# Will this change to a Trainium2 kernel pass its check?

The kernel runs 3 model parts in a row (starcoder3, gmlpb, pe) on the 8 cores of one Trainium2 chip. It is written with Tile and Bass and kept as a source tree under src/, which a build step joins into one file. The check builds it, runs it in the instruction-level simulator with the race detector on, and compares the outputs with a reference. The source before the change passes.

## The change

~~~diff
--- a/src/gmlp/order.py
+++ b/src/gmlp/order.py
@@ -4,10 +4,10 @@
 from src.star.order import fill
 def run(s):
     ring, big = s.banks.ring(1, 2), s.banks.ring(3, 4)
-    x, ready = s.y0[:64, :512], s.m["y0", 0]
+    x, ready = s.y0[:64, :512], list(s.m["y0", 0])
     for b in (0, 1):
         enter.norm_in(s, b, x, ready)
-        fill(s, 2 if b else 5)
+        fill(s, 2 if b else 3)
         enter.turn(s, b, ring)
         enter.project(s, b, big)
         if b == 0:
@@ -23,12 +23,11 @@
         if b == 0:
             plan.load_win1(s, (3,), s.m["gate"])
             plan.load_rest1(s)
-            down.pull(s, 0, 4, 1)
         fill(s, 2)
         out = (s.gX, s.y1)[b]
         ready = [gate.leave(s, b, ring, x, out)]
         if b == 0:
-            down.own(s, 0, 4, 1)
+            down.own(s, 0, 64, 80, s.down_ring, s.act)
             down.send_rows(s, 0)
             s.sp.wait(win0_over, (s.pe, s.pe.n))
             eplan.load(s, ("w_k",), None)
--- a/src/gmlp/pos.py
+++ b/src/gmlp/pos.py
@@ -9,7 +9,7 @@
             last = pe.e.transpose(half(ps)[:, r * 128 : (r + 1) * 128], s.wpos_raw[:, p, r * 128 : (r + 1) * 128], s.c["ident"])
         done = pe.mark(last)
         reads.append(done)
-        clock.wait(done, s.m["residual_sent"], s.m["h_read"])
+        clock.wait(done, s.m["residual_sent"], s.m["h_read"], s.m["folded", 0])
         out, src = s.posT[b][:, :, p * 128 : (p + 1) * 128], half(ps)[:, :512].rearrange("p (r q) -> p r q", r=4)
         mark = clock.mark(clock.e.copy(out, src) if clock is s.act else clock.e.tensor_copy(out, src))
         ring.give(i, mark)
--- a/src/pe/order.py
+++ b/src/pe/order.py
@@ -10,11 +10,12 @@
     enter.own_columns(s, s.pid["pool"])
     plan.store_y1(s)
     enter.normalise(s, [B(i) for i in (1, 2, 3, 4)])
-    down.pull(s, 1, 0, 5)
+    down.pull(s)
     big, small = B(1, 2), B(3, 4)
     for n in ("w_k", "w_q", "w_v"):
         qkv.evacuate(s, n, qkv.block(s, n, big), big, small)
     qkv.turn_v(s, small)
+    down.send(s, 3)
     sr, tr, mr = B(1, 2), B(3, 4), B(5)
     for u in range(9):
         if u < 6:
@@ -29,20 +30,21 @@
     attend.send(s)
     fill(s, 99)
     s.m["down_over"] = [(s.pe, s.pe.n)]
-    down.own(s, 1, 0, 5)
+    down.own_pulled(s)
     down.send_rows(s, 1)
-    for j in (3, 4, 5):
-        down.send_group2(s, j, s.m["emixall"])
     for t in range(3):
         out.tile(s, t, B(1, 2))
     out.send_stats(s)
-    down.own_block(s, 3, B(0), s.act)
-    down.own_block(s, 4, B(5), s.act)
+    down.send(s, 4)
+    down.own(s, 3, 0, 80, B(0), s.act)
     out.normalise(s, B(3))
-    down.own_block(s, 5, B(0), s.act)
+    down.send(s, 5, after=s.m["eh2"])
+    down.own(s, 4, 0, 80, B(0), s.act)
     down.send_rows(s, 2)
     mlp.up(s, B(1, 2, 3))
     out.send_residual(s)
     mlp.down(s, B(4, 5, 6, 7))
+    down.own(s, 5, 0, 80, B(0), s.act)
+    down.send_rows(s, 3)
     mlp.own(s, B(1, 2))
 
--- a/src/schedule.py
+++ b/src/schedule.py
@@ -50,7 +50,7 @@
 def finish(s, done):
     s.pool.wait(*s.exchange.last, *s.exchange.reads)
     s.pool.mark(s.pool.e.nop())
-    shown = {"all2": s.all2, "out1": s.out1, **{("all0", g): t for g, t in enumerate(s.all0)}}
+    shown = {"all2": s.all2, "out1": s.out1, **{("all0", r): t for r, t in enumerate(s.all0)}}
     for key, t in shown.items():
         count, n = s.m[key]
         done[count.sem, n] = [t[:, :]]
@@ -59,9 +59,9 @@
         done[e.sem, e.n] = []
     done[s.act.sem, s.act.n] = rest + [b[:] for b in s.arena.banks]
 def store(nc, s, outs):
-    for g, (f, n) in enumerate(down.GROUPS):
-        nc.sync.dma_start(out=outs[0][:, f * 512 : (f + n) * 512], in_=s.all0[g][:, :])
-        if g == 0:
+    for r, (f, n) in enumerate(down.ROWS):
+        nc.sync.dma_start(out=outs[0][:, f * 512 : (f + n) * 512], in_=s.all0[r][:, :])
+        if r == 0:
             nc.sync.dma_start(out=outs[1], in_=s.out1[:, :])
     nc.sync.dma_start(out=outs[2], in_=s.all2[:, :])
 
--- a/src/star/down.py
+++ b/src/star/down.py
@@ -3,17 +3,18 @@
 from src.common.plan import region
 from src.star.config import N, CHUNKS, TILES, D
 GROUPS = ((0, 1), (1, 2), (3, 3))
+ROWS = ((0, 1), (1, 2), (3, 2), (5, 1))
 def place(s):
     s.wd = region(s, "B").take("wd", [128, 6, D])
     e = region(s, "E")
     one = e.take("part1", [128, TILES, 1024])
     s.bd80 = region(s, "E").take("bd80", [80, D])
     s.part = [region(s, "E", 10240).take("part0", [128, TILES, 512]), one, e.take("part2", [128, TILES, 1536])]
-    at = 25600
-    s.red = [region(s, "E", at).take("red0", [80, 512]), region(s, "E", at + 1024).take("red1", [80, 1024])]
+    s.red = region(s, "E", 25600).take("red", [80, 1024])
+    s.got0 = region(s, "G", s.xown_byte).take("got0", [80, 8, 512])
+    s.got = region(s, "D").take("got", [80, 8, 1536])
     s.y0 = region(s, "C").take("y0", [80, D])
-    s.got = region(s, "D").take("got", [80, 8, 1536])
-    s.all0 = [s.nc.dram_tensor(f"all0_{g}", [640, 512 * n], s.y0.dtype) for g, (_, n) in enumerate(GROUPS)]
+    s.all0 = [s.nc.dram_tensor(f"all0_{r}", [640, 512 * n], s.y0.dtype) for r, (_, n) in enumerate(ROWS)]
 def load(s, after):
     s.m["bd80"] = s.stream.load(s.bd80, s.ins[N + "b_down"].partition_broadcast(80), after)
     s.m["wd"] = s.stream.slices(s.wd, rows(s.ins[N + "w_down"]), 1)
@@ -35,41 +36,45 @@
         pe.wait(s.m["wd"][k])
         last = pe.e.matmul(ps, lhsT=s.hid[:, k, t * 128 : (t + 1) * 128], rhs=s.wd[:, k, j * 512 : (j + 1) * 512], start=k == 0, stop=k == 5)
     done = pe.mark(last)
-    over = (s.m["mixall_read"], s.m.get("x2b"), s.m.get(("part_read", 0)) if g == 2 else None)
+    over = (s.m["mixall_read"], s.m.get("x2b"), s.m["part_sent", 0] if g == 2 else None)
     clock.wait(done, *over)
     out = s.part[g][:, t, at : at + 512]
     mark = clock.mark(clock.e.copy(out, ps) if clock is s.act else clock.e.tensor_copy(out, ps))
     ring.give(b, mark)
     s.m.setdefault(("partial", g), {})[j, t] = mark
-def signal(s, g, t0, n):
-    s.m["ready", g, t0] = s.exchange.signal(f"rdy{g}_{t0}", [m for (_, t), m in s.m["partial", g].items() if t0 <= t < t0 + n])
-def pull(s, g, t0, n):
-    s.pool.wait(*s.m["mixall_read"], *s.m.get("red_free", []))
-    done, read = s.exchange.pull(f"dn{g}_{t0}", s.red[g][16 * t0 : 16 * (t0 + n)], s.part[g][:, t0 : t0 + n], "R (S p) i f -> S (i p) f", s.m["ready", g, t0])
-    s.m.setdefault(("sum", g), []).append(done)
-    s.m.setdefault(("part_read", g), []).append(read)
-def own(s, g, t0, n):
-    f, w = GROUPS[g]
-    p, js = slice(16 * t0, 16 * (t0 + n)), slice(f * 512, (f + w) * 512)
-    s.dve.wait(s.m["sum", g], s.m["x2b"])
+def signal(s):
+    s.m["ready"] = s.exchange.signal("rdy", list(s.m["partial", 1].values()))
+def pull(s):
+    s.m["sum"], s.m["part_read"] = s.exchange.pull("dn1", s.red, s.part[1], "R (S p) i f -> S (i p) f", s.m["ready"])
+def own_pulled(s):
+    s.dve.wait(s.m["sum"], s.m["x2b"])
     x = s.x2s.rearrange("p R f -> p (R f)")
-    mark = s.dve.mark(s.dve.e.tensor_tensor(s.y0[p, js], s.red[g][p], x[p, js], ALU.add))
-    s.m.setdefault(("y0", g), []).append(mark)
-    s.m.setdefault("red_free", []).append(mark)
-def send_group2(s, j, after):
-    at = slice(512 * (j - 3), 512 * (j - 2))
-    marks = [m for (jj, _), m in s.m["partial", 2].items() if jj == j]
-    s.m["got", j] = s.exchange.scatter(f"dn{j}", s.got[:, :, at], s.part[2][:, :, at], "R (S p) i f -> S (i p) R f", [*marks, after])
-def own_block(s, j, ring, clock):
+    mark = s.dve.mark(s.dve.e.tensor_tensor(s.y0[:, 512:1536], s.red, x[:, 512:1536], ALU.add))
+    s.m["y0", 1] = s.m["y0", 2] = mark
+def send(s, j, t0=0, n=TILES, after=None):
+    g = 2 if j else 0
+    at = slice(512 * (j - 3), 512 * (j - 2)) if j else slice(0, 512)
+    got = s.got if j else s.got0
+    marks = [m for (jj, t), m in s.m["partial", g].items() if jj == j and t0 <= t < t0 + n]
+    if (j, t0) == (0, 0):
+        marks.append(s.exchange.signal("free", [s.m["residual_sent"], *s.m["h_read"]]))
+    mark = s.exchange.scatter(f"dn{j}_{t0}", got[16 * t0 : 16 * (t0 + n), :, at], s.part[g][:, t0 : t0 + n, at], "R (S p) i f -> S (i p) R f", [*marks, after])
+    s.m.setdefault(("got", j), []).append(mark)
+    s.m.setdefault(("part_sent", g), []).append(s.exchange.read)
+def own(s, j, first, last, ring, clock):
     js = slice(j * 512, (j + 1) * 512)
-    res = (s.c["ident"][:80, :80], s.x2s.rearrange("p R f -> p (R f)")[:, js], s.m["x2b"])
-    b, ps, mark = fold(s, s.got[:, :, 512 * (j - 3) : 512 * (j - 2)], 80, s.m["got", j], ring, [res])
+    got = s.got[:, :, 512 * (j - 3) : 512 * (j - 2)] if j else s.got0
+    res = (s.c["ident"][:last, :last], s.x2s.rearrange("p R f -> p (R f)")[:last, js], s.m["x2b"])
+    b, ps, mark = fold(s, got, last, s.m["got", j], ring, [res])
     clock.wait(mark)
-    done = clock.mark(clock.e.copy(s.y0[:, js], ps) if clock is s.act else clock.e.tensor_copy(s.y0[:, js], ps))
+    out, src = s.y0[first:last, js], ps[first:last]
+    done = clock.mark(clock.e.copy(out, src) if clock is s.act else clock.e.tensor_copy(out, src))
     ring.give(b, done)
-    s.m.setdefault(("y0", 2), []).append(done)
-def send_rows(s, g):
-    f, w = GROUPS[g]
-    out = s.all0[g][:, :].rearrange("(i s p) f -> s i p f", s=8, p=16)
-    s.m["all0", g] = s.exchange.to_root(f"y0_{g}", lambda rank: out[rank], s.y0[:, f * 512 : (f + w) * 512], s.m["y0", g])
+    s.m["folded", j] = mark
+    s.m["y0", j] = [*s.m.get(("y0", j), []), done]
+def send_rows(s, r):
+    f, w = ROWS[r]
+    out = s.all0[r][:, :].rearrange("(i s p) f -> s i p f", s=8, p=16)
+    ready = [s.m["y0", j] for j in range(f, f + w)]
+    s.m["all0", r] = s.exchange.to_root(f"y0_{r}", lambda rank: out[rank], s.y0[:, f * 512 : (f + w) * 512], ready)
 
--- a/src/star/order.py
+++ b/src/star/order.py
@@ -91,7 +91,7 @@
     for t in range(5):
         for third, _ in enumerate(out.tile(s, t, wo)):
             next(s.attention, None)
-            if t >= 2 and third == 1:
+            if t in (2, 3) and third == 1:
                 norm2.turn(s, t - 2, s.flip_ring)
         norm2.send_stats(s, t)
         if t:
@@ -100,12 +100,14 @@
     attention_over = [(s.pe, s.pe.n), (s.dve, s.dve.n), (s.act, s.act.n), (s.pool, s.pool.n), *s.m["mix_read"]]
     ring = B(2, 3, 4)
     up.block(s, 0, 0, ring)
-    norm2.turn(s, 3, s.flip_ring)
+    norm2.turn(s, 2, s.flip_ring)
     norm2.normalise(s, 4)
     up.block(s, 0, 1, ring)
+    norm2.turn(s, 3, s.flip_ring)
+    up.block(s, 0, 2, ring)
     norm2.turn(s, 4, s.flip_ring)
     down.send_residual(s)
-    for m in range(2, 6):
+    for m in range(3, 6):
         up.block(s, 0, m, ring)
     down.load(s, [s.m["h2", 4], *s.m["mixall_read"], *(s.m["acc", 1, j] for j in range(3)), s.m["vT", 1], s.m["kv_read", 1]])
     gplan.load_first(s, attention_over)
@@ -116,24 +118,23 @@
         if m == 2:
             for t in range(2):
                 down.partial(s, 0, t, s.down_ring, (s.dve, s.act)[t % 2])
-            down.signal(s, 0, 0, 2)
-        if m == 3:
-            down.pull(s, 0, 0, 2)
+            down.send(s, 0, 0, 2)
     up_over = [(s.pe, s.pe.n), (s.act, s.act.n)]
     for t in (2, 3):
         down.partial(s, 0, t, s.down_ring, (s.dve, s.act)[t % 2])
-    down.signal(s, 0, 2, 2)
-    down.pull(s, 0, 2, 2)
-    gplan.load_second(s, up_over, s.m["sum", 0])
+    down.send(s, 0, 2, 2)
+    gplan.load_second(s, up_over, s.m["got", 0])
     eplan.load_early(s, up_over)
-    down.own(s, 0, 0, 4)
     s.bulk = iter([(0, 4)] + [(j, t) for j in range(1, 6) for t in range(5)])
+    fill(s, 1)
+    down.send(s, 0, 4, 1)
+    down.own(s, 0, 0, 64, s.down_ring, s.act)
 def fill(s, n):
     for _ in range(n):
         j, t = next(s.bulk, (None, None))
         if j is None:
             return
         down.partial(s, j, t, s.down_ring, s.act)
-        if (j, t) in ((0, 4), (2, 4)):
-            down.signal(s, *((0, 4, 1) if j == 0 else (1, 0, 5)))
+        if (j, t) == (2, 4):
+            down.signal(s)
 
~~~

## Review

The diff places the new tile got0 in region G at s.xown_byte and moves red to byte 25600 of region E. Which lines of src set xown_byte, and which other tiles are taken from regions G, D and E?

~~~text
$ grep -rnE 'xown_byte|region\(s, "[GDE]"|def region|residual_sent|"h_read"' src
src/pe/plan.py:24:    s.elm = region(s, "E", 28672).take("elm", [48, D])
src/pe/plan.py:28:    g = region(s, "G", 2304, 4864)
src/pe/plan.py:31:    q = region(s, "G", s.xown_byte, s.xown_byte + 4096)
src/pe/plan.py:32:    r = region(s, "G", s.xown_byte + 8192, s.q_byte)
src/schedule.py:31:    g = s.g = region(s, "G")
src/common/plan.py:12:def region(s, span, first=0, last=None):
src/gmlp/pos.py:12:        clock.wait(done, s.m["residual_sent"], s.m["h_read"])
src/gmlp/plan.py:8:    d = region(s, "D")
src/gmlp/plan.py:10:    old = region(s, "G", s.xown_byte)
src/gmlp/plan.py:19:    s.rows_a, s.rows_c = d.take("rows_a", [128, 1024]), region(s, "D", 28672).take("rows_c", [128, 1024])
src/gmlp/plan.py:20:    s.y1 = region(s, "D", 27648).take("y1", [64, 512])
src/star/down.py:8:    e = region(s, "E")
src/star/down.py:10:    s.bd80 = region(s, "E").take("bd80", [80, D])
src/star/down.py:11:    s.part = [region(s, "E", 10240).take("part0", [128, TILES, 512]), one, e.take("part2", [128, TILES, 1536])]
src/star/down.py:13:    s.red = [region(s, "E", at).take("red0", [80, 512]), region(s, "E", at + 1024).take("red1", [80, 1024])]
src/star/down.py:15:    s.got = region(s, "D").take("got", [80, 8, 1536])
src/star/down.py:22:    s.m["residual_sent"] = s.exchange.read
src/star/first.py:7:    f, b, d = region(s, "F"), region(s, "B"), region(s, "D")
src/star/first.py:12:    s.x80 = region(s, "D", 18432).take("x80", [80, D])
src/star/norm2.py:9:    t = region(s, "G", 2304, 2304 + 2560)
src/star/norm2.py:15:    s.h2 = region(s, "D").take("h2", [128, TILES, 8, 3, 128])
src/star/norm2.py:38:    s.m["h_read"] = [*s.m.get("h_read", []), s.exchange.read]
src/star/up.py:7:    q = region(s, "G", s.q_byte)
src/star/attend.py:11:    e = region(s, "E")
src/star/qkv.py:14:    s.x2s = region(s, "G", at).take("x2s", [80, 8, 384])
src/star/out.py:8:    s.xown_byte = g.at_ - g.first
~~~

xown_byte is set at src/star/out.py:8, and src/gmlp/plan.py:10 opens the same region at the same offset as got0 in the diff. What does src/gmlp/plan.py place there, and which waits guard its loads?

~~~text
$ cat -n src/gmlp/plan.py | sed -n '1,70p'
1	from src.common.kit import BF, F32, rows
2	from src.common.plan import region
3	from src.gmlp.config import N
4	def place(s):
5	    f, c, a = region(s, "F"), region(s, "C", 6144), region(s, "A")
6	    s.win = [f.take("win0", [128, 4, 3072]), a.take("win1", [128, 4, 3072])]
7	    s.wout = [c.take("wout0", [128, 12, 512]), a.take("wout1", [128, 12, 512])]
8	    d = region(s, "D")
9	    s.wpos_raw = d.take("wpos_raw", [128, 4, 512])
10	    old = region(s, "G", s.xown_byte)
11	    s.posT = [old.take(f"posT{b}", [128, 4, 512]) for b in (0, 1)]
12	    s.gX = d.take("gX", [64, 512], F32)
13	    s.gxn, s.ghT = d.take("gxn", [64, 512]), d.take("ghT", [128, 4, 64])
14	    s.uv = d.take("uv", [128, 1536])
15	    s.sv, s.mixed = d.take("sv", [128, 4, 192]), d.take("mixed", [128, 4, 192])
16	    s.gate, s.gpT = d.take("gate", [64, 8, 192]), d.take("gpT", [128, 12, 64])
17	    s.gs = [d.take(f"gs{b}", [128, 192]) for b in (0, 1)]
18	    s.bs = [d.take(f"bs{b}", [128, 192]) for b in (0, 1)]
19	    s.rows_a, s.rows_c = d.take("rows_a", [128, 1024]), region(s, "D", 28672).take("rows_c", [128, 1024])
20	    s.y1 = region(s, "D", 27648).take("y1", [64, 512])
21	    s.gsm, s.gtmp = d.take("gsm", [128, 48], F32), d.take("gtmp", [64, 512], F32)
22	    s.bin_rows, s.bout_rows = [s.rows_a, s.rows_c], [s.rows_a[96:97, :512], s.rows_a[96:97, 512:]]
23	def load_first(s, after):
24	    st, ins = s.stream, s.ins
25	    s.m["win", 0] = st.slices(s.win[0], rows(ins[N + "w_in0"]), 1, after)
26	    s.m["wout", 0] = st.slices(s.wout[0], rows(ins[N + "w_out0"]), 6)
27	def _rows(s, out, b):
28	    return [s.stream.load(out[32 * i : 32 * i + 1, :], b[i * 1024 : (i + 1) * 1024].unsqueeze(0)) for i in range(3)]
29	def load_second(s, up_over, quiet):
30	    st, ins = s.stream, s.ins
31	    s.sp.wait(*up_over)
32	    s.m["bin", 0] = _rows(s, s.rows_a, ins[N + "b_in0"])
33	    s.sp.wait(*quiet)
34	    s.m["wpos", 0] = st.load(s.wpos_raw, rows(ins[N + "w_pos0"]))
35	    s.m["bout"] = [st.load(s.bout_rows[b], ins[N + f"b_out{b}"].unsqueeze(0)) for b in (0, 1)]
36	    s.m["gsbs"] = []
37	    for b in (0, 1):
38	        s.m["gsbs"] += [st.load(s.gs[b], ins[N + f"g_s{b}"].partition_broadcast(128)), st.load(s.bs[b], ins[N + f"b_s{b}"].partition_broadcast(128))]
39	    load_win1(s, (0, 1), None)
40	def load_win1(s, ks, after):
41	    s.sp.wait(after)
42	    w = rows(s.ins[N + "w_in1"])
43	    for k in ks:
44	        s.m.setdefault(("win", 1), []).append(s.stream.load(s.win[1][:, k : k + 1], w[:, k : k + 1]))
45	def load_rest1(s):
46	    s.m["bin", 1] = _rows(s, s.rows_c, s.ins[N + "b_in1"])
47	    s.m["wpos", 1] = s.stream.load(s.wpos_raw, rows(s.ins[N + "w_pos1"]), s.m["pos_turned", 0])
48	    s.m["wout", 1] = s.stream.slices(s.wout[1], rows(s.ins[N + "w_out1"]), 6)
~~~

src/gmlp/plan.py:10-11 places posT0 and posT1, both [128, 4, 512], from s.xown_byte, where the diff also starts got0. posT0 writes may then hit rows 64 to 79 of got0. At which point of src/gmlp/order.py, touched by the diff, is posT[b] filled, against the second down.own of column block 0?

~~~text
$ cat -n src/gmlp/order.py | sed -n '1,50p'
1	from src.gmlp import enter, gate, plan, pos
2	from src.pe import plan as eplan
3	from src.star import down
4	from src.star.order import fill
5	def run(s):
6	    ring, big = s.banks.ring(1, 2), s.banks.ring(3, 4)
7	    x, ready = s.y0[:64, :512], s.m["y0", 0]
8	    for b in (0, 1):
9	        enter.norm_in(s, b, x, ready)
10	        fill(s, 2 if b else 5)
11	        enter.turn(s, b, ring)
12	        enter.project(s, b, big)
13	        if b == 0:
14	            win0_over = (s.pe, s.pe.n)
15	        pos.turn(s, b, ring, s.act)
16	        enter.send_side(s, b)
17	        if b == 0:
18	            plan.load_win1(s, (2,), s.m["sv"])
19	        else:
20	            eplan.load(s, ("w_q",), s.m["sv"])
21	        fill(s, 3)
22	        gate.mix(s, b, big)
23	        if b == 0:
24	            plan.load_win1(s, (3,), s.m["gate"])
25	            plan.load_rest1(s)
26	            down.pull(s, 0, 4, 1)
27	        fill(s, 2)
28	        out = (s.gX, s.y1)[b]
29	        ready = [gate.leave(s, b, ring, x, out)]
30	        if b == 0:
31	            down.own(s, 0, 4, 1)
32	            down.send_rows(s, 0)
33	            s.sp.wait(win0_over, (s.pe, s.pe.n))
34	            eplan.load(s, ("w_k",), None)
35	        x = out
36	    eplan.load(s, ("w_v",), s.m["gate"])
37	    gate.send(s, ready[0])
38	    eplan.load(s, ("w_o", "w_up", "w_down"), s.m["all1", 0])
39	    eplan.load_scales(s)
40	    s.m["block1_over"] = [(s.pe, s.pe.n), (s.dve, s.dve.n), (s.act, s.act.n)]
~~~

src/gmlp/order.py:15 calls pos.turn for block 0 before line 31, where the diff puts own(0, 64, 80). Candidate hazards: posT against got0 rows 64 to 79; got0 against x_own data before arrival; red and part2 in region E; got in D; the exchange queue order. What do partial and load wait on?

~~~text
$ cat -n src/star/down.py | sed -n '1,50p'
1	from src.common.fold import fold
2	from src.common.kit import ALU, rows
3	from src.common.plan import region
4	from src.star.config import N, CHUNKS, TILES, D
5	GROUPS = ((0, 1), (1, 2), (3, 3))
6	def place(s):
7	    s.wd = region(s, "B").take("wd", [128, 6, D])
8	    e = region(s, "E")
9	    one = e.take("part1", [128, TILES, 1024])
10	    s.bd80 = region(s, "E").take("bd80", [80, D])
11	    s.part = [region(s, "E", 10240).take("part0", [128, TILES, 512]), one, e.take("part2", [128, TILES, 1536])]
12	    at = 25600
13	    s.red = [region(s, "E", at).take("red0", [80, 512]), region(s, "E", at + 1024).take("red1", [80, 1024])]
14	    s.y0 = region(s, "C").take("y0", [80, D])
15	    s.got = region(s, "D").take("got", [80, 8, 1536])
16	    s.all0 = [s.nc.dram_tensor(f"all0_{g}", [640, 512 * n], s.y0.dtype) for g, (_, n) in enumerate(GROUPS)]
17	def load(s, after):
18	    s.m["bd80"] = s.stream.load(s.bd80, s.ins[N + "b_down"].partition_broadcast(80), after)
19	    s.m["wd"] = s.stream.slices(s.wd, rows(s.ins[N + "w_down"]), 1)
20	def send_residual(s):
21	    s.m["x2s"] = s.exchange.scatter("x2", s.x2s, s.x2, "R (S p) i f -> S (i p) R f", [s.m["x2", t] for t in range(TILES)])
22	    s.m["residual_sent"] = s.exchange.read
23	def add_bias(s):
24	    x = s.x2s.rearrange("p R f -> p (R f)")
25	    s.dve.wait(s.m["x2s"], s.m["bd80"])
26	    s.m["x2b"] = s.dve.mark(s.dve.e.tensor_tensor(x, x, s.bd80, ALU.add))
27	def partial(s, j, t, ring, clock):
28	    pe = s.pe
29	    g = next(i for i, (f, n) in enumerate(GROUPS) if f <= j < f + n)
30	    at = 512 * (j - GROUPS[g][0])
31	    c = next(i for i, (f, n) in enumerate(CHUNKS) if f <= t < f + n)
32	    b, ps = ring.take(pe)
33	    pe.wait(s.m["hid", c])
34	    for k in range(6):
35	        pe.wait(s.m["wd"][k])
36	        last = pe.e.matmul(ps, lhsT=s.hid[:, k, t * 128 : (t + 1) * 128], rhs=s.wd[:, k, j * 512 : (j + 1) * 512], start=k == 0, stop=k == 5)
37	    done = pe.mark(last)
38	    over = (s.m["mixall_read"], s.m.get("x2b"), s.m.get(("part_read", 0)) if g == 2 else None)
39	    clock.wait(done, *over)
40	    out = s.part[g][:, t, at : at + 512]
41	    mark = clock.mark(clock.e.copy(out, ps) if clock is s.act else clock.e.tensor_copy(out, ps))
42	    ring.give(b, mark)
43	    s.m.setdefault(("partial", g), {})[j, t] = mark
44	def signal(s, g, t0, n):
45	    s.m["ready", g, t0] = s.exchange.signal(f"rdy{g}_{t0}", [m for (_, t), m in s.m["partial", g].items() if t0 <= t < t0 + n])
46	def pull(s, g, t0, n):
47	    s.pool.wait(*s.m["mixall_read"], *s.m.get("red_free", []))
48	    done, read = s.exchange.pull(f"dn{g}_{t0}", s.red[g][16 * t0 : 16 * (t0 + n)], s.part[g][:, t0 : t0 + n], "R (S p) i f -> S (i p) f", s.m["ready", g, t0])
49	    s.m.setdefault(("sum", g), []).append(done)
50	    s.m.setdefault(("part_read", g), []).append(read)
~~~

The changed own calls fold with a row count and a got mark, and the diff alters the posT wait. Where in src are fold, scatter, signal, pull and to_root defined, and which lines read or write posT and xown?

~~~text
$ grep -rnE 'def (fold|scatter|signal|pull|to_root|take|turn)|posT|xown|class |import fold|fold\(' src
src/pe/mlp.py:1:from src.common.fold import fold_halves
src/pe/plan.py:19:    s.ex2, s.exown = a.take("ex2", [128, TILES, 128]), a.take("exown", [128, TILES, 128])
src/pe/plan.py:31:    q = region(s, "G", s.xown_byte, s.xown_byte + 4096)
src/pe/plan.py:32:    r = region(s, "G", s.xown_byte + 8192, s.q_byte)
src/pe/enter.py:9:    s.m["exown"] = s.pool.mark(s.pool.e.tensor_copy(s.exown, from_))
src/pe/attend.py:13:def turn(s, u, ring):
src/pe/qkv.py:33:def turn_v(s, ring):
src/pe/out.py:17:    dve.wait(done, s.m["els"], s.m["exown"])
src/pe/out.py:21:    x2 = dve.mark(dve.e.scalar_tensor_tensor(s.ex2[:, t], d, 1.0, s.exown[:, t], ALU.mult, ALU.add, accum_out=s.est[:, t, 0:1]))
src/common/clock.py:1:class Count:
src/common/clock.py:10:class Clock(Count):
src/common/clock.py:27:class Ring:
src/common/clock.py:30:    def take(self, clock):
src/common/arena.py:4:class Arena:
src/common/arena.py:21:class Region:
src/common/arena.py:24:    def take(self, name, shape, dtype=BF):
src/common/banks.py:2:class Banks:
src/common/banks.py:8:class BankRing:
src/common/banks.py:11:    def take(self, clock):
src/common/stream.py:3:class Stream:
src/common/state.py:6:class State:
src/common/vectors.py:22:def turn(s, ring):
src/common/fold.py:1:def fold(s, got, p, arrived, ring, extra=()):
src/common/fold.py:11:def fold_halves(s, got, p, n, arrived, ring, bias):
src/common/exchange.py:7:class Exchange:
src/common/exchange.py:25:    def signal(self, name, after=()):
src/common/exchange.py:32:    def pull(self, name, out, in_, pattern, ready, **sizes):
src/common/exchange.py:42:    def scatter(self, name, out, in_, pattern, after=(), **sizes):
src/common/exchange.py:44:    def to_root(self, name, out_of, in_, after=()):
src/common/softmax.py:4:class Rings:
src/common/softmax.py:28:def turn(s, pi, p, ready, nb, out, ring, clock, r):
src/build.py:43:class Module:
src/build.py:112:            self.edit(n.lineno, line.index(n.name.encode(), line.index(b"class " if isinstance(n, ast.ClassDef) else b"def ", n.col_offset) + 4), n.name, self.prefix + n.name)
src/gmlp/pos.py:2:def turn(s, b, ring, clock):
src/gmlp/pos.py:4:    s.m["posT", b] = []
src/gmlp/pos.py:13:        out, src = s.posT[b][:, :, p * 128 : (p + 1) * 128], half(ps)[:, :512].rearrange("p (r q) -> p r q", r=4)
src/gmlp/pos.py:16:        s.m["posT", b].append(mark)
src/gmlp/gate.py:11:    pe.wait(ready, *s.m["posT", b])
src/gmlp/gate.py:18:                last = pe.e.matmul(o, lhsT=s.posT[b][:, r, p * 128 : (p + 1) * 128], rhs=s.sv[:, r], start=r == 0, stop=r == 3)
src/gmlp/plan.py:10:    old = region(s, "G", s.xown_byte)
(55 lines in all)
~~~

Lines 27-43 of src/star/down.py show partial waiting on hid and wd on PE, and on its matmul, mixall_read, x2b and, for group 2, part_read 0 on the copying engine; the grep puts fold at src/common/fold.py:1, but gives no row range. Which partitions and bytes of got does fold read when last is 80, and after which wait?

~~~text
$ cat -n src/common/fold.py | sed -n '1,30p'
1	def fold(s, got, p, arrived, ring, extra=()):
2	    pe, n, ident = s.pe, got.shape[2], s.c["ident"]
3	    b, ps = ring.take(pe)
4	    for lhsT, rhs, ready in extra:
5	        pe.wait(ready)
6	        pe.e.matmul(ps[:p, :n], lhsT=lhsT, rhs=rhs, start=lhsT is extra[0][0], stop=False)
7	    pe.wait(arrived)
8	    for r in range(8):
9	        last = pe.e.matmul(ps[:p, :n], lhsT=ident[:p, :p], rhs=got[:p, r], start=not extra and r == 0, stop=r == 7)
10	    return b, ps[:p, :n], pe.mark(last)
11	def fold_halves(s, got, p, n, arrived, ring, bias):
12	    pe, ident = s.pe, s.c["ident"]
13	    ones, row, ready = bias
14	    b, ps = ring.take(pe)
15	    pe.wait(ready)
16	    for h in range(2):
17	        pe.e.matmul(ps[64 * h : 64 * h + p, :n], lhsT=ones, rhs=row[:, h * n : (h + 1) * n], start=True, stop=False)
18	    pe.wait(*arrived)
19	    for r in range(8):
20	        for h in range(2):
21	            last = pe.e.matmul(ps[64 * h : 64 * h + p, :n], lhsT=ident[:p, :p], rhs=got[:p, r, h * n : (h + 1) * n], start=False, stop=r == 7)
22	    return b, ps, pe.mark(last)
~~~

With last 80, src/common/fold.py:8-9 reads rows 0 to 79 of got in all eight slots, after the arrival mark of line 7. got0 slots 0 to 3 share posT0's 4096 bytes per row. Does pos.turn write all four 128-column pieces on 128 partitions, and what stands before the writes?

~~~text
$ cat -n src/gmlp/pos.py | sed -n '1,22p'
1	from src.common.banks import half
2	def turn(s, b, ring, clock):
3	    pe, reads = s.pe, []
4	    s.m["posT", b] = []
5	    for p in range(4):
6	        i, ps = ring.take(pe)
7	        pe.wait(s.m["wpos", b], s.m["ident"])
8	        for r in range(4):
9	            last = pe.e.transpose(half(ps)[:, r * 128 : (r + 1) * 128], s.wpos_raw[:, p, r * 128 : (r + 1) * 128], s.c["ident"])
10	        done = pe.mark(last)
11	        reads.append(done)
12	        clock.wait(done, s.m["residual_sent"], s.m["h_read"])
13	        out, src = s.posT[b][:, :, p * 128 : (p + 1) * 128], half(ps)[:, :512].rearrange("p (r q) -> p r q", r=4)
14	        mark = clock.mark(clock.e.copy(out, src) if clock is s.act else clock.e.tensor_copy(out, src))
15	        ring.give(i, mark)
16	        s.m["posT", b].append(mark)
17	    s.m["pos_turned", b] = reads
~~~

pos.turn copies all four pieces onto 128 partitions, behind folded 0; the diff sends (0, 4, 1) before the first own, so that fold's list also holds the last arrival. Separately, the diff moves norm2.turn of tile 2 behind up.block of chunk 0. What does up.block wait on?

~~~text
$ grep -rnE 'CHUNKS|TILES =|def |wait\(|exchange\.|h2|xown|x2 =|s\.x2,|at_' src/star/up.py
4:from src.star.config import N, CHUNKS, T
5:def place(s):
9:def load(s, first, last, after):
11:def block(s, c, m, ring):
12:    f, n = CHUNKS[c]
16:    pe.wait(*(s.m["h2", t] for t in range(f, f + n)))
18:        pe.wait(s.m["wu"][k])
19:        last = pe.e.matmul(ps[:, :w], lhsT=s.wu[:, k, m * 128 : (m + 1) * 128], rhs=s.h2[:, f : f + n, k // 3, k % 3], start=k == 0, stop=k == 23)
21:    act.wait(done)
~~~

src/star/up.py:12-16 makes block wait on h2 of every tile of its chunk, with the tile range taken from CHUNKS; the range itself was not shown. What are the CHUNKS, which line sets h2, and which lines name got, red and h_read?

~~~text
$ grep -rnE 'CHUNKS\b.*=|m\["h2"|m\["h_read"|s\.got\b|s\.red\b|"got"|"part_read"|xown_byte|q_byte =|"mixall_read"\] =|"x2b"|wd\b.*take|down\.(place|load)|plan\.place|send_row|s\.x2 ?=|s\.x2,|"x2",' src
src/pe/order.py:33:    down.send_rows(s, 1)
src/pe/order.py:43:    down.send_rows(s, 2)
src/pe/plan.py:31:    q = region(s, "G", s.xown_byte, s.xown_byte + 4096)
src/pe/plan.py:32:    r = region(s, "G", s.xown_byte + 8192, s.q_byte)
src/schedule.py:43:    s.q_byte = g.at_ - g.first
src/schedule.py:47:    down.place(s)
src/schedule.py:48:    gplan.place(s)
src/schedule.py:49:    eplan.place(s)
src/gmlp/pos.py:12:        clock.wait(done, s.m["residual_sent"], s.m["h_read"])
src/gmlp/order.py:32:            down.send_rows(s, 0)
src/gmlp/plan.py:10:    old = region(s, "G", s.xown_byte)
src/star/down.py:7:    s.wd = region(s, "B").take("wd", [128, 6, D])
src/star/down.py:13:    s.red = [region(s, "E", at).take("red0", [80, 512]), region(s, "E", at + 1024).take("red1", [80, 1024])]
src/star/down.py:15:    s.got = region(s, "D").take("got", [80, 8, 1536])
src/star/down.py:21:    s.m["x2s"] = s.exchange.scatter("x2", s.x2s, s.x2, "R (S p) i f -> S (i p) R f", [s.m["x2", t] for t in range(TILES)])
src/star/down.py:26:    s.m["x2b"] = s.dve.mark(s.dve.e.tensor_tensor(x, x, s.bd80, ALU.add))
src/star/down.py:31:    c = next(i for i, (f, n) in enumerate(CHUNKS) if f <= t < f + n)
src/star/down.py:38:    over = (s.m["mixall_read"], s.m.get("x2b"), s.m.get(("part_read", 0)) if g == 2 else None)
src/star/down.py:48:    done, read = s.exchange.pull(f"dn{g}_{t0}", s.red[g][16 * t0 : 16 * (t0 + n)], s.part[g][:, t0 : t0 + n], "R (S p) i f -> S (i p) f", s.m["ready", g, t0])
src/star/down.py:50:    s.m.setdefault(("part_read", g), []).append(read)
src/star/down.py:54:    s.dve.wait(s.m["sum", g], s.m["x2b"])
src/star/down.py:56:    mark = s.dve.mark(s.dve.e.tensor_tensor(s.y0[p, js], s.red[g][p], x[p, js], ALU.add))
src/star/down.py:62:    s.m["got", j] = s.exchange.scatter(f"dn{j}", s.got[:, :, at], s.part[2][:, :, at], "R (S p) i f -> S (i p) R f", [*marks, after])
src/star/down.py:65:    res = (s.c["ident"][:80, :80], s.x2s.rearrange("p R f -> p (R f)")[:, js], s.m["x2b"])
src/star/down.py:66:    b, ps, mark = fold(s, s.got[:, :, 512 * (j - 3) : 512 * (j - 2)], 80, s.m["got", j], ring, [res])
src/star/down.py:71:def send_rows(s, g):
src/star/config.py:7:CHUNKS = ((0, 2), (2, 3))
src/star/norm2.py:17:    s.m["stats", t] = s.exchange.gather(f"st{t}", s.norm_got[t], s.norm_st[:, t], "R p t -> S p R t", [s.m["x2", t]])
src/star/norm2.py:37:    s.m["h2", t] = s.exchange.gather(f"h{t}", s.h2[:, t], s.hown[t], "R p h t -> S p R h t", [mark])
src/star/norm2.py:38:    s.m["h_read"] = [*s.m.get("h_read", []), s.exchange.read]
src/star/order.py:99:    s.m["mixall_read"] = [(s.pe, s.pe.n)]
src/star/order.py:110:    down.load(s, [s.m["h2", 4], *s.m["mixall_read"], *(s.m["acc", 1, j] for j in range(3)), s.m["vT", 1], s.m["kv_read", 1]])
src/star/up.py:16:    pe.wait(*(s.m["h2", t] for t in range(f, f + n)))
src/star/out.py:8:    s.xown_byte = g.at_ - g.first
src/star/out.py:10:    s.x2 = g.take("x2", [128, TILES, 384])
src/star/out.py:35:    act.wait(x2, s.m.get(("x2", t - 1)))
src/star/out.py:36:    s.m["x2", t] = act.mark(act.e.activation(s.junk, s.x2[:, t], ACT.Square, accum_out=st[:, 1:2]))
~~~

src/star/config.py:7 gives chunk 0 tiles 0 and 1, so the moved turns of tiles 2 to 4 still precede up.block of chunk 1; h2 is set at src/star/norm2.py:37. Scatter, signal and pull sit in src/common/exchange.py. Who waits on each signal count, and does scatter's mark cover all eight senders?

~~~text
$ cat -n src/common/exchange.py | sed -n '1,65p'
1	from concourse.replica_groups import CoreAddress, get_dma_mask_from_physical, logical_to_physical_core_id
2	from src.common.clock import Count
3	from src.common.kit import ALU
4	ALL = [list(range(8))]
5	LANES = 6
6	ROOT_TOTAL = 96
7	class Exchange:
8	    def __init__(self, tc, pool):
9	        self.tc, self.pool, self.n = tc, pool, 0
10	        self.lanes = [Count(tc, f"sent{i}") for i in range(LANES)]
11	        self.last, self.reads = [None] * LANES, []
12	    def _lane(self):
13	        i = self.n % LANES
14	        self.n += 1
15	        self.pool.wait(self.last[i])
16	        return i, self.lanes[i]
17	    def _send(self, name, out, in_, after, sizes, **form):
18	        arrived = Count(self.tc, "x_" + name)
19	        barrier = {} if self.n else dict(bir_kernel_barrier=ALL)
20	        i, lane = self._lane()
21	        self.pool.wait(*after)
22	        self.pool.e.remote_dma_broadcast_einops(out, in_, arrived.sem, lane.sem, sizes=sizes or None, **form, **barrier)
23	        self.last[i] = self.read = lane.expect(self.pool.e.remote_dma_broadcast_local_sem_inc)
24	        return arrived.expect(16)
25	    def signal(self, name, after=()):
26	        arrived = Count(self.tc, "x_" + name)
27	        i, lane = self._lane()
28	        self.pool.wait(*after)
29	        ins = self.pool.e.remote_sem_update_broadcast(arrived.sem, lane.sem).ins
30	        self.last[i] = lane.expect(ins.local_sem_inc())
31	        return arrived.expect(ins.remote_sem_inc())
32	    def pull(self, name, out, in_, pattern, ready, **sizes):
33	        read = Count(self.tc, "x_" + name)
34	        i, lane = self._lane()
35	        self.pool.wait(ready)
36	        ins = self.pool.e.remote_dma_broadcast_einops(out, in_, read.sem, lane.sem, reduce=pattern, op=ALU.add, sizes=sizes or None).ins
37	        self.last[i] = lane.expect(self.pool.e.remote_dma_broadcast_local_sem_inc)
38	        self.reads.append(read.expect(ins.remote_sem_inc()))
39	        return self.last[i], self.reads[-1]
40	    def gather(self, name, out, in_, pattern, after=(), **sizes):
41	        return self._send(name, out, in_, after, sizes, repeat=pattern)
42	    def scatter(self, name, out, in_, pattern, after=(), **sizes):
43	        return self._send(name, out, in_, after, sizes, rearrange=pattern)
44	    def to_root(self, name, out_of, in_, after=()):
45	        return self._direct(name, lambda rank: [(0, out_of(rank), in_)], 16, ROOT_TOTAL, after)
46	    def to_group(self, name, parts_of, after=()):
47	        near = lambda rank: [(4 * (rank // 4) + r, out, in_) for out, in_ in parts_of(rank) for r in range(4)]
48	        n = 16 * len(near(0))
49	        return self._direct(name, near, n, n, after)
50	    def _direct(self, name, sends_of, most, total, after):
51	        arrived = Count(self.tc, "x_" + name)
52	        i, lane = self._lane()
53	        self.pool.wait(*after)
54	        local, arrivals = {}, [0] * 8
55	        for arm in self.pool.e.switch_core_id():
56	            rank, base = arm.logical % 8, arm.logical - arm.logical % 8
57	            engines = 0
58	            for to, out, in_ in sends_of(rank):
59	                phys = logical_to_physical_core_id(base + to, arm.node_id_4)
60	                peer, mask = CoreAddress.from_physical(phys), get_dma_mask_from_physical(arm.pa.phys, phys)
61	                self.pool.e.remote_dma(out, in_, arrived.sem, lane.sem, peer.pnc, peer.rid, mask)
62	                engines += mask.bit_count()
63	                if rank not in local:
64	                    arrivals[to] += mask.bit_count()
65	            local[rank] = engines
~~~

src/common/exchange.py:17-31 has the pool wait, then expect a count on a named semaphore, so the free signal orders got0 arrivals behind every sender's h_read. to_group reaches four cores only. The diff sends block 3 into got of region D with no mark from the peers: which exchanges and all1 waits stand ahead on the pool?

~~~text
$ grep -rnE 'exchange\.(to_group|to_root|gather|scatter|signal|pull)|"all1"|"emixall"|"eh2"|region\(s, "D"' src
src/pe/mlp.py:9:        pe.wait(s.m["e", "w_up"], s.m["eh2"])
src/pe/mlp.py:32:        s.m["egot", j] = s.exchange.scatter(f"edn{j}", s.egot[:48, :, j * 512 : (j + 1) * 512], s.epart[:, :, j * 512 : (j + 1) * 512], "R (S p) i f -> S (i p) R f", marks)
src/pe/mlp.py:46:    s.m["all2"] = s.exchange.to_root("y2", lambda rank: out[rank], s.y2, marks)
src/pe/order.py:35:        down.send_group2(s, j, s.m["emixall"])
src/pe/plan.py:9:    s.all1 = c.take("all1", [128, 4, 512])
src/pe/plan.py:10:    s.emixall = c.take("emixall", [128, 8, T])
src/pe/plan.py:12:    s.ehT, s.eh2, s.ex2s = a.take("ehT", [128, 8, T]), a.take("eh2", [128, 8, T]), a.take("ex2s", [48, 8, 128])
src/pe/plan.py:50:    s.m["out1"] = s.stream.load(s.out1[:, :].rearrange("(i p) f -> p i f", p=128), s.all1, [s.m["all1", 0], s.m["all1", 3]])
src/pe/enter.py:8:    s.pool.wait(s.m["all1", 0], s.m["block1_over"])
src/pe/enter.py:12:    dve.wait(s.m["all1", 0], s.m["block1_over"])
src/pe/attend.py:34:    s.m["emixall"] = s.exchange.gather("emix", s.emixall, s.emix, "R p t -> S p R t", [s.m["emix", h] for h in (0, 1)])
src/pe/out.py:12:    pe.wait(s.m["emixall"])
src/pe/out.py:26:    s.m["est"] = s.exchange.gather("est", s.egot_st, s.est, "R p i t -> S p R i t", [s.m["ex2", t] for t in range(TILES)])
src/pe/out.py:28:    s.m["ex2s"] = s.exchange.scatter("ex2", s.ex2s, s.ex2, "R (S p) i f -> S (i p) R f", [s.m["ex2", t] for t in range(TILES)])
src/pe/out.py:42:    s.m["eh2"] = s.exchange.gather("eh", s.eh2, s.ehown, "R p t -> S p R t", [mark])
src/gmlp/order.py:38:    eplan.load(s, ("w_o", "w_up", "w_down"), s.m["all1", 0])
src/gmlp/gate.py:30:    s.m["gate"] = s.exchange.scatter(f"gate{b}", s.gate, s.mixed, "R (S p) i f -> S (i p) R f", marks)
src/gmlp/gate.py:64:        s.m["all1", first] = s.exchange.gather(f"y1_{first}", out, in_, "R (i p) f -> S (R p) i f", [ready], p=16)
src/gmlp/plan.py:8:    d = region(s, "D")
src/gmlp/plan.py:19:    s.rows_a, s.rows_c = d.take("rows_a", [128, 1024]), region(s, "D", 28672).take("rows_c", [128, 1024])
src/gmlp/plan.py:20:    s.y1 = region(s, "D", 27648).take("y1", [64, 512])
src/gmlp/enter.py:58:    s.m["sv"] = s.exchange.scatter(f"sv{b}", s.sv, v, "R (i p) (S f) -> S (R p) i f", [done], p=16)
src/star/down.py:15:    s.got = region(s, "D").take("got", [80, 8, 1536])
src/star/down.py:21:    s.m["x2s"] = s.exchange.scatter("x2", s.x2s, s.x2, "R (S p) i f -> S (i p) R f", [s.m["x2", t] for t in range(TILES)])
src/star/down.py:45:    s.m["ready", g, t0] = s.exchange.signal(f"rdy{g}_{t0}", [m for (_, t), m in s.m["partial", g].items() if t0 <= t < t0 + n])
src/star/down.py:48:    done, read = s.exchange.pull(f"dn{g}_{t0}", s.red[g][16 * t0 : 16 * (t0 + n)], s.part[g][:, t0 : t0 + n], "R (S p) i f -> S (i p) f", s.m["ready", g, t0])
src/star/down.py:62:    s.m["got", j] = s.exchange.scatter(f"dn{j}", s.got[:, :, at], s.part[2][:, :, at], "R (S p) i f -> S (i p) R f", [*marks, after])
src/star/down.py:74:    s.m["all0", g] = s.exchange.to_root(f"y0_{g}", lambda rank: out[rank], s.y0[:, f * 512 : (f + w) * 512], s.m["y0", g])
src/star/first.py:7:    f, b, d = region(s, "F"), region(s, "B"), region(s, "D")
src/star/first.py:12:    s.x80 = region(s, "D", 18432).take("x80", [80, D])
src/star/first.py:53:    s.m["ln_all"] = s.exchange.gather("ln", s.ln_all, sm[:, 36:38], "R (i p) c -> S (R p) i c", [ready], p=16)
src/star/norm2.py:15:    s.h2 = region(s, "D").take("h2", [128, TILES, 8, 3, 128])
src/star/norm2.py:17:    s.m["stats", t] = s.exchange.gather(f"st{t}", s.norm_got[t], s.norm_st[:, t], "R p t -> S p R t", [s.m["x2", t]])
src/star/norm2.py:37:    s.m["h2", t] = s.exchange.gather(f"h{t}", s.h2[:, t], s.hown[t], "R p h t -> S p R h t", [mark])
src/star/attend.py:59:    s.m["mixall", t] = s.exchange.gather(f"mix{t}", s.mixall[t], s.mix[t], "R p h t -> S p R h t", [s.m["mix", t]])
src/star/qkv.py:62:    s.m["kv_all", p] = s.exchange.to_group(f"kv{p}", parts_of, [mark])
~~~

src/gmlp/gate.py:64 gathers all1 from all ranks and src/pe/enter.py:8 makes the pool wait on it, so block 3's got arrives after block 1 everywhere. On posT0 over got0: does take in src/common/arena.py give the two tiles the same bytes, and does any wait attach to a second take?

~~~text
$ cat -n src/common/arena.py | sed -n '1,50p'
1	from src.common.kit import BF, F32, KB
2	SBUF_BYTES = 206 * KB
3	WIDTH = {BF: 2, F32: 4}
4	class Arena:
5	    def __init__(self, nc, stack):
6	        self.nc, self.placed, self.names = nc, [], set()
7	        self.start = (nc.sbuf_base + 31) // 32 * 32
8	        self.slab = stack.enter_context(nc.sbuf_tensor("slab", [128, SBUF_BYTES // 2], BF))
9	        assert nc.sbuf_base >= self.start + SBUF_BYTES
10	        self.banks = [stack.enter_context(nc.psum_tensor(f"bank{i}", [128, 512], F32)) for i in range(8)]
11	    def at(self, name, byte, shape, dtype=BF):
12	        n = WIDTH[dtype]
13	        for s in shape[1:]:
14	            n *= s
15	        assert byte % 32 == 0 and byte + n <= SBUF_BYTES, (name, byte, n)
16	        assert name not in self.names, name
17	        self.names.add(name)
18	        t = self.nc.alloc_sbuf_tensor_at(name, list(shape), dtype, offset=self.start + byte)
19	        self.placed.append(t)
20	        return t[tuple(slice(None) for _ in shape)]
21	class Region:
22	    def __init__(self, arena, first, last):
23	        self.arena, self.first, self.last, self.at_ = arena, first, last, first
24	    def take(self, name, shape, dtype=BF):
25	        n = WIDTH[dtype]
26	        for s in shape[1:]:
27	            n *= s
28	        t = self.arena.at(name, self.at_, shape, dtype)
29	        self.at_ += (n + 31) // 32 * 32
30	        assert self.at_ <= self.last, (name, self.at_, self.last)
31	        return t
32	    def reset(self):
33	        self.at_ = self.first
~~~

src/common/arena.py:18-29 places each take at a fixed byte, so got0 and posT0 share bytes from s.xown_byte. How the check labels a read of another tensor's bytes was not seen. Does the changed kernel fail at the second fold of block 0?

## Verdict

1. The change scatters column block 0 into got0 at s.xown_byte of region G and folds it twice: rows 0-63 in star, rows 0-79 after gate.leave of block 0.
2. Before, red0 in region E held those sums; posT waited on residual_sent and h_read (pos.py:12).
3. Main risk: gmlp/plan.py:10-11 puts posT0 at the same byte, and arena.py:24-31 adds no wait. posT0 is 4*512*2 = 4096 bytes per partition, which is slots 0-3 of got0 (512*2 = 1024 bytes each). pos.turn writes all 128 partitions at order.py:15, before the second own at line 31.
4. The new wait on folded 0 then names the first fold. Since (0,4,1) is sent before it, that fold waits on all three arrivals; a DMA race is thus closed. gate.py:11 makes PE wait on posT before the second fold.
5. fold.py:8-9 with last 80 then reads slots 0-3 holding posT0, so rows 64-79 are wrong. This likely fires.
6. Closed: chunk 0 is tiles 0-1 (config.py:7, up.py:16), so the moved turns do not block; the free signal follows residual_sent and h_read; block 3's got follows all1 (gate.py:64, pe/enter.py:8).
7. Open: the PSUM banks of the new rings, the later sends of blocks 4 and 5; both weigh less than step 5.

Forecast: bad read.

## The check

~~~text
tile_stack_starcoder3_gmlpb_pe.py: 39 modules, 1658 lines
E   concourse.bass_interp.WorkerFailure: Worker process crashed during simulation: 1 (exit code 1), 2 (exit code 1), 3 (exit code 1), 4 (exit code 1), 5 (exit code 1), 6 (exit code 1), 7 (exit code 1), 8 (exit code 1)
E   Worker 1 raised RuntimeError: Attempt to read data for sbuf tensor timed_kernel/got0_204 (id: 109) accessed memory that's potentially conflicting with
E     - timed_kernel/posT0_212 (debug: Some(OpDebugInfo(OpDebugInfoData { op_name: None, tensorizer_id: None, filename: Some("tile_stack_starcoder3_gmlpb_pe.py"), lineno: Some(93), bass_funcname: Some("common_arena__Arena.at"), kernel_name: Some("test_tile_stack_starcoder3_gmlpb_pe:timed_kernel"), 
E    [len(self.mem_ids) = 194]
E   caused by RuntimeError: in instruction I-19953: OpDebugInfo(OpDebugInfoData { op_name: None, tensorizer_id: None, filename: Some("tile_stack_starcoder3_gmlpb_pe.py"), lineno: Some(569), bass_funcname: Some("common_fold__fold"), kernel_name: Some("test_tile_stack_starcoder3_gmlpb_pe:timed_kernel"), 
E   (The other workers' errors are in this exception's `raised`, and on stderr.)
1 failed
~~~

## Finding the cause

The run failed as a bad read: fold reads got0 at bytes last written through posT0. A likely cure puts the second own of block 0 before pos.turn. Which banks does down_ring hold, and where does down.own stand, against ring (1, 2) and big (3, 4) of src/gmlp/order.py?

~~~text
$ grep -rnE 'down_ring|down\.own|down\.send\(|win0_over|pos\.turn|gate\.leave|banks\.ring|banks\.of|folded' src
src/pe/order.py:6:    B = s.banks.ring
src/pe/order.py:18:    down.send(s, 3)
src/pe/order.py:33:    down.own_pulled(s)
src/pe/order.py:38:    down.send(s, 4)
src/pe/order.py:39:    down.own(s, 3, 0, 80, B(0), s.act)
src/pe/order.py:41:    down.send(s, 5, after=s.m["eh2"])
src/pe/order.py:42:    down.own(s, 4, 0, 80, B(0), s.act)
src/pe/order.py:47:    down.own(s, 5, 0, 80, B(0), s.act)
src/gmlp/pos.py:12:        clock.wait(done, s.m["residual_sent"], s.m["h_read"], s.m["folded", 0])
src/gmlp/order.py:6:    ring, big = s.banks.ring(1, 2), s.banks.ring(3, 4)
src/gmlp/order.py:14:            win0_over = (s.pe, s.pe.n)
src/gmlp/order.py:15:        pos.turn(s, b, ring, s.act)
src/gmlp/order.py:28:        ready = [gate.leave(s, b, ring, x, out)]
src/gmlp/order.py:30:            down.own(s, 0, 64, 80, s.down_ring, s.act)
src/gmlp/order.py:32:            s.sp.wait(win0_over, (s.pe, s.pe.n))
src/star/down.py:73:    s.m["folded", j] = mark
src/star/order.py:9:    B = s.banks.ring
src/star/order.py:87:    B = s.banks.ring
src/star/order.py:115:    s.down_ring = B(5, 6, 7, 0)
src/star/order.py:120:                down.partial(s, 0, t, s.down_ring, (s.dve, s.act)[t % 2])
src/star/order.py:121:            down.send(s, 0, 0, 2)
src/star/order.py:124:        down.partial(s, 0, t, s.down_ring, (s.dve, s.act)[t % 2])
src/star/order.py:125:    down.send(s, 0, 2, 2)
src/star/order.py:130:    down.send(s, 0, 4, 1)
src/star/order.py:131:    down.own(s, 0, 0, 64, s.down_ring, s.act)
src/star/order.py:137:        down.partial(s, j, t, s.down_ring, s.act)
~~~

The grep shows down_ring as banks 5, 6, 7 and 0 at src/star/order.py:115, apart from banks 1 to 4 of src/gmlp/order.py:6, and the second own at src/gmlp/order.py:30 behind pos.turn at line 15. Does the kernel pass with that own ahead of pos.turn?

The message names got0, read by fold at bytes last written through posT0. src/gmlp/plan.py:10-11 places posT0 at s.xown_byte, where the change puts got0, so slots 0 to 3 of got0 are posT0's 4096 bytes per partition. pos.turn of block 0 (src/gmlp/order.py:15) fills posT0 on 128 partitions, while own(s, 0, 64, 80) stands at line 30 and folds rows 0 to 79 of got0, of which the first fold read rows 0 to 63. The wait on folded 0 in src/gmlp/pos.py:12 takes the mark that exists when pos.turn is called, which is the first fold's, from src/star/order.py:131. The line that set it off is the second own, put behind pos.turn. Ahead of it, the mark is the second fold's.

~~~diff
--- a/src/gmlp/order.py
+++ b/src/gmlp/order.py
@@ -12,6 +12,7 @@
         enter.project(s, b, big)
         if b == 0:
             win0_over = (s.pe, s.pe.n)
+            down.own(s, 0, 64, 80, s.down_ring, s.act)
         pos.turn(s, b, ring, s.act)
         enter.send_side(s, b)
         if b == 0:
@@ -27,7 +28,6 @@
         out = (s.gX, s.y1)[b]
         ready = [gate.leave(s, b, ring, x, out)]
         if b == 0:
-            down.own(s, 0, 64, 80, s.down_ring, s.act)
             down.send_rows(s, 0)
             s.sp.wait(win0_over, (s.pe, s.pe.n))
             eplan.load(s, ("w_k",), None)
~~~

The check likely passes: both folds of block 0 then precede the first posT0 write, folded 0 names the second fold, and y0 rows 64 to 79 receive the sums of got0. The send of the rows stays where it was. The sends of blocks 4 and 5 remain the less certain part.

~~~text
tile_stack_starcoder3_gmlpb_pe.py: 39 modules, 1658 lines
Relative error of output 0 in the simulator: 5.265e-03
Relative error of output 1 in the simulator: 7.726e-03
Relative error of output 2 in the simulator: 8.421e-03
1 passed
~~~

The fix was run again with one part left out at a time (lines of the changed kernel):
- src/gmlp/order.py:15: needed; without it: E   concourse.bass_interp.WorkerFailure: Worker process crashed during simulation: 1 (exit code 1), 2 (exit code 1), 3 (exit code 1), 4 (exit code 1), 5 (exit code 1), 6 (exit code 1), 7 (exit code 1)
- src/gmlp/order.py:30: needed; without it: E   concourse.bass_interp.WorkerFailure: Worker process crashed during simulation: 1 (exit code 1), 2 (exit code 1), 3 (exit code 1), 4 (exit code 1), 5 (exit code 1), 6 (exit code 1), 7 (exit code 1)

## Why

The change places got0 at s.xown_byte in region G, where src/gmlp/plan.py:10-11 also places posT0, so slots 0 to 3 of got0 share posT0's bytes. In src/gmlp/order.py, pos.turn of block 0 filled posT0 before the second down.own; the mark of folded 0 that src/gmlp/pos.py:12 then took was the first fold's. The second fold reads rows 0 to 79 in all eight slots, and the run stopped in fold, on a read of got0 potentially conflicting with posT0. With the second own moved ahead of pos.turn, the check passed. Leaving out either half of the move crashed workers; those printed lines do not show why. In these runs, folding got0 after posT0 had been written over it failed, and folding it before held, while the source before the change had no got0.

Read before the verdict: src/gmlp/plan.py:1-70, src/gmlp/order.py:1-50, src/star/down.py:1-50, src/common/fold.py:1-30, src/gmlp/pos.py:1-22, src/common/exchange.py:1-65, src/common/arena.py:1-50.
